# Will this change to a Trainium2 kernel pass its check?

The kernel runs 3 model parts in a row (tinyllama, hgrn, minicpm2) on the 8 cores of one Trainium2 chip. It is written with Tile and Bass and kept as a source tree under src/, which a build step joins into one file. The check builds it, runs it in the instruction-level simulator with the race detector on, and compares the outputs with a reference. The source before the change passes.

## The change

~~~diff
--- a/src/common/consts.py
+++ b/src/common/consts.py
@@ -35,9 +35,9 @@
     def __init__(self, kit):
         self.kit, self.rows, self.cols, self.used, self.at = kit, kit.take("vec_rows"), kit.take("vecs"), 0, {}
         kit.nc.vector.memset(self.rows[:], 0.0)
-    def add(self, name, src, n, width=P, own=False):
+    def add(self, name, src, n, width=P):
         self.at[name] = self.used
-        self.kit.stream.small(self.rows[self.used : self.used + n, 0:width], src.rearrange("(n w) -> n w", w=width), own)
+        self.kit.stream.small(self.rows[self.used : self.used + n, 0:width], src.rearrange("(n w) -> n w", w=width))
         self.used += n
     def add_copies(self, name, src, copies):
         self.at[name] = self.used
--- a/src/common/kit.py
+++ b/src/common/kit.py
@@ -18,10 +18,11 @@
     vectors: object = None
     kept: dict = field(default_factory=dict)
     def start(self):
-        self.pid = self.nc.gpsimd.partition_id()
         self.consts = Consts(self)
         self.vectors = Vectors(self)
         self.glu_ring = Ring(self.arena, "glu_both", "glu_act")
+    def find_core(self):
+        self.pid = self.nc.sync.partition_id()
     def take(self, name):
         return self.arena.take(name)
     def bank(self, ring, shape, **kw):
--- a/src/common/stream.py
+++ b/src/common/stream.py
@@ -6,28 +6,21 @@
 class Load:
     tile: object
     moves: tuple
-    own: bool = False
 class Stream:
     def __init__(self, tc):
         self.tc, self.nc, self.turn = tc, tc.nc, 0
         self.ring = [tc.alloc_semaphore(f"stream{i}") for i in range(RING)]
     def push(self, loads, after=None):
         for load in loads:
-            if load.own:
+            sem = self.ring[self.turn % RING]
+            self.turn += 1
+            with self.tc.tile_critical(name=f"load{self.turn}", done={(sem, 16 * len(load.moves)): [load.tile[:]]}) as section:
                 for out, src in load.moves:
-                    self.nc.gpsimd.dma_start(out=out, in_=src)
-            else:
-                self._send(load, after)
-    def _send(self, load, after):
-        sem = self.ring[self.turn % RING]
-        self.turn += 1
-        with self.tc.tile_critical(name=f"load{self.turn}", done={(sem, 16 * len(load.moves)): [load.tile[:]]}) as section:
-            for out, src in load.moves:
-                self.nc.sync.dma_start(out=out, in_=src).then_inc(sem, 16)
-        if after is not None:
-            self.tc.add_manual_dep(section, after.ins.name, SYNC, reason="leave the DMA engines to the exchange")
-    def small(self, out, src, own=False):
-        (self.nc.gpsimd if own else self.nc.sync).dma_start(out=out, in_=src)
+                    self.nc.sync.dma_start(out=out, in_=src).then_inc(sem, 16)
+            if after is not None:
+                self.tc.add_manual_dep(section, after.ins.name, SYNC, reason="leave the DMA engines to the exchange")
+    def small(self, out, src):
+        self.nc.sync.dma_start(out=out, in_=src)
 def whole(tile, src):
     return Load(tile, ((tile[:], src),))
 
--- a/src/hgrn/ffn.py
+++ b/src/hgrn/ffn.py
@@ -9,7 +9,7 @@
 def down_loads(kit):
     tile = kit.take("h_w_down.0")
     kit.kept["h_w_down"] = Weights(kit, "h_w_down", CORES * len(HID_TILES), 1, [tile])
-    return [Load(tile, ((tile[:], rows(kit.ins["hgrn_w_mdown"][:, kit.own_clipped(OWN, D)])),), own=True)]
+    return [Load(tile, ((tile[:], rows(kit.ins["hgrn_w_mdown"][:, kit.own_clipped(OWN, D)])),))]
 def gate_up(kit, c):
     gx_all, ss_all = kit.kept["h_feed"][c]
     rstd, hid = kit.take(f"h_rstd{c}"), kit.take(f"h_hid{c}")
--- a/src/hgrn/oproj.py
+++ b/src/hgrn/oproj.py
@@ -8,7 +8,7 @@
 def loads(kit):
     kit.kept["h_w_o"] = w = kit.take("h_w_o")
     src = kit.ins["hgrn_w_o"][:, kit.own_clipped(OWN, D)]
-    return [Load(w, ((w[:], rows(src, CT)),), own=True)]
+    return [Load(w, ((w[:], rows(src, CT)),))]
 def send(kit, c):
     got = kit.boxes.next(c)[0:CT]
     kit.line.gather(got, kit.kept["h_mixT"][c][:])
--- a/src/hgrn/vectors.py
+++ b/src/hgrn/vectors.py
@@ -2,7 +2,7 @@
 def add(kit):
     own = kit.own_clipped(OWN, D)
     for name in ("g_a", "b_o", "g_m"):
-        kit.vectors.add(f"h_{name}", kit.ins[f"hgrn_{name}"][own], 2, own=True)
+        kit.vectors.add(f"h_{name}", kit.ins[f"hgrn_{name}"][own], 2)
     for name in ("b_u", "b_f"):
         kit.vectors.add(f"h_{name}", kit.ins[f"hgrn_{name}"], 2, width=CT)
 
--- a/src/schedule.py
+++ b/src/schedule.py
@@ -45,19 +45,19 @@
     push(t_embed.loads(kit))
     kit.start()
     t_embed.small_loads(kit)
-    push(t_qkv.loads(kit) + t_oproj.loads(kit))
+    push(t_qkv.loads(kit))
+    kit.find_core()
+    push(t_oproj.loads(kit))
+def first_layer(kit):
+    push = kit.stream.push
+    t_embed.run(kit)
+    t_qkv.double_key(kit)
+    t_qkv.run(kit)
+    late = t_ffn.loads(kit)
+    push(late[:6])
     t_vectors.add(kit)
     h_vectors.add(kit)
     m_setup.vectors(kit)
-def first_layer(kit):
-    push = kit.stream.push
-    t_embed.run(kit)
-    t_qkv.run(kit)
-    late = t_ffn.loads(kit)
-    push(late[:6])
-    kit.vectors.finish()
-    h_project.biases(kit)
-    m_setup.matrices(kit)
     t_attention.start(kit)
     t_attention.scores(kit, 0)
     t_attention.scores(kit, 1)
@@ -67,6 +67,9 @@
     t_oproj.send(kit, 0)
     t_attention.mix(kit, 2)
     t_oproj.send(kit, 1)
+    kit.vectors.finish()
+    h_project.biases(kit)
+    m_setup.matrices(kit)
     for c in range(COUNT):
         mark = t_oproj.run(kit, c)
     push(late[6:] + t_ffn.down_loads(kit), after=mark)
--- a/src/tinyllama/oproj.py
+++ b/src/tinyllama/oproj.py
@@ -10,7 +10,7 @@
     kit.kept["t_w_o"] = w = Weights(kit, "t_w_o", KT, 1)
     kit.kept["t_x_own"] = x = kit.take("t_x_own")
     own = kit.ins["tinyllama_x"][:, kit.own(OWN)].rearrange("(j p) f -> p j f", p=HALF)
-    return [Load(x, ((x[:], own),), own=True), *w.loads((0, rows(kit.ins["tinyllama_w_o"])))]
+    return [*w.loads((0, rows(kit.ins["tinyllama_w_o"]))), Load(x, ((x[:], own),))]
 def send(kit, c):
     got = kit.boxes.next(c)
     kit.line.gather(got, kit.kept["t_mixT"][c][:])
--- a/src/tinyllama/plan.py
+++ b/src/tinyllama/plan.py
@@ -3,7 +3,6 @@
 from src.common.chunks import HALF, HALVES, TOKENS, WIDTH
 from src.common.types import BF16, CORES, F32, P
 from src.tinyllama.config import D, E, GU_PARTS, HEADS, HID, HID_TILES, KT, OWN, TILES
-QKV = HEADS * E + 3 * E
 PLAN = [
     *[Buf(f"t_x{j}", (P, D), BF16, "start", "start") for j in range(TILES)],
     Buf("norm_junk0", (P, D), BF16, "start", "start"),
@@ -12,7 +11,9 @@
     Buf("t_gain", (P, KT), F32, "start", "start"),
     Buf("t_fac", (P, TILES), F32, "start", "t_qkv"),
     Buf("t_hT", (P, KT, TOKENS), BF16, "start", "t_qkv"),
-    *weights.bufs("t_w_qkv", KT, QKV, 1, "start", "t_qkv"),
+    Buf("t_w_q", (P, KT, HEADS * E), BF16, "start", "t_qkv"),
+    *[Buf(f"t_w_{name}", (P, KT, E), BF16, "start", "t_qkv") for name in "kv"],
+    Buf("t_w_kk", (P, KT, 2 * E), BF16, "start", "t_qkv"),
     Buf("t_cos_tok", (P, TILES, 4, 32), BF16, "start", "t_qkv"),
     Buf("t_sin_tok", (P, TILES, 4, 32), BF16, "start", "t_qkv"),
     *[Buf(f"t_{name}", (P, TOKENS), BF16, "start", "t_qkv") for name in ("cos", "sin")],
--- a/src/tinyllama/qkv.py
+++ b/src/tinyllama/qkv.py
@@ -1,18 +1,21 @@
 from src.common import rope
 from src.common.matmul import accumulate
+from src.common.stream import whole
 from src.common.types import P
-from src.common.weights import Weights
 from src.tinyllama import embed
-from src.tinyllama.config import E, HEADS, KT, TILES
-Q = HEADS * E
+from src.tinyllama.config import E, KT, TILES
 def loads(kit):
-    kit.kept["t_w_qkv"] = w = Weights(kit, "t_w_qkv", KT, 1)
-    q, k, v = (kit.ins[f"tinyllama_w_{name}"].rearrange("(p k) n -> p k n", k=KT) for name in "qkv")
-    return w.loads((0, q), (Q, k), (Q + E, k), (Q + 2 * E, v))
+    kit.kept["t_w_qkv"] = {name: kit.take(f"t_w_{name}") for name in "kqv"}
+    return [whole(w, kit.ins[f"tinyllama_w_{name}"].rearrange("(p k) n -> p k n", k=KT)) for name, w in kit.kept["t_w_qkv"].items()]
+def double_key(kit):
+    once, twice = kit.kept["t_w_qkv"]["k"], kit.take("t_w_kk")
+    for d in range(2):
+        kit.nc.gpsimd.tensor_copy(twice[:, :, d * E : (d + 1) * E], once[:])
+    kit.kept["t_w_qkv"]["k"] = twice
 def run(kit):
     hT, w = kit.kept.pop("t_hT"), kit.kept.pop("t_w_qkv")
     cos, sin = kit.take("t_cos"), kit.take("t_sin")
-    keys = project(kit, hT, w, 2)
+    keys = project(kit, hT, w["k"], 0)
     embed.spread_factors(kit)
     for tok, out in zip(kit.kept.pop("t_tables"), (cos, sin)):
         rope.tables(kit, tok, out)
@@ -21,25 +24,25 @@
     def turn(m, ps, out, factors):
         return rope.turn(kit, ps[:], kit.take(f"t_raw{m}")[:], kit.take(f"t_tmp{m}")[:], cos[:], sin[:], out[:], factors[:])
     rest = turn(2, keys, k, plain)
-    low = project(kit, hT, w, 0)
+    low = project(kit, hT, w["q"], 0)
     rest()
     rest = turn(0, low, q0, scaled)
-    high = project(kit, hT, w, 1)
+    high = project(kit, hT, w["q"], 1)
     rest()
     rest = turn(1, high, q1, scaled)
-    values(kit, hT, w)
+    values(kit, hT, w["v"])
     rest()
     kit.kept["t_kqv"] = (k, (q0, q1), kit.kept.pop("t_v"))
 def project(kit, hT, w, m):
     ps = kit.bank("acc", [P, hT.shape[-1]])
-    accumulate(kit.nc, ps[:], [(w.at(k, m * P, P), hT[:, k, :]) for k in range(KT)])
+    accumulate(kit.nc, ps[:], [(w[:, k, m * P : (m + 1) * P], hT[:, k, :]) for k in range(KT)])
     return ps
 def values(kit, hT, w):
     nc = kit.nc
     v, fac = kit.take("t_v"), kit.kept.pop("t_fac")
     for j in range(TILES):
         ps = kit.bank("acc", [P, E])
-        accumulate(nc, ps[:], [(hT[:, k, j * P : (j + 1) * P], w.at(k, Q + 2 * E, E)) for k in range(KT)])
+        accumulate(nc, ps[:], [(hT[:, k, j * P : (j + 1) * P], w[:, k, :]) for k in range(KT)])
         nc.scalar.mul(v[:, j, :], ps[:], fac[:, j : j + 1])
     kit.kept["t_v"] = v
 
~~~

## Review

The diff moves partition_id from gpsimd to sync, moves the vector loads behind late[:6] in first_layer, and moves vectors.finish behind t_oproj.send. Starting from the schedule.py hunk: in what order do the pushes stand, and what calls lie around the moved ones?

~~~text
$ cat -n src/schedule.py | sed -n '1,80p'
1	from src.common import boxes, consts, outputs, steps, workspace
2	from src.common.arena import Arena
3	from src.common.banks import Banks
4	from src.common.chunks import COUNT
5	from src.common.evac import Evac
6	from src.common.exchange import Line
7	from src.common.kit import Kit
8	from src.common.outputs import Outputs
9	from src.common.stream import Stream
10	from src.common.types import PE
11	from src.hgrn import enter as h_enter
12	from src.hgrn import ffn as h_ffn
13	from src.hgrn import oproj as h_oproj
14	from src.hgrn import plan as h_plan
15	from src.hgrn import project as h_project
16	from src.hgrn import vectors as h_vectors
17	from src.minicpm2 import attention as m_attention
18	from src.minicpm2 import cache as m_cache
19	from src.minicpm2 import close as m_close
20	from src.minicpm2 import ffn as m_ffn
21	from src.minicpm2 import oproj as m_oproj
22	from src.minicpm2 import plan as m_plan
23	from src.minicpm2 import qkv as m_qkv
24	from src.minicpm2 import setup as m_setup
25	from src.tinyllama import attention as t_attention
26	from src.tinyllama import embed as t_embed
27	from src.tinyllama import ffn as t_ffn
28	from src.tinyllama import oproj as t_oproj
29	from src.tinyllama import plan as t_plan
30	from src.tinyllama import qkv as t_qkv
31	from src.tinyllama import vectors as t_vectors
32	def run(tc, ins, outs):
33	    plan = [*consts.PLAN, *workspace.PLAN, *boxes.PLAN, *outputs.PLAN, *t_plan.PLAN, *h_plan.PLAN, *m_plan.PLAN]
34	    with tc.sbuf_pool(name="arena", bufs=1) as sbuf, tc.psum_pool(name="banks", bufs=1) as psum:
35	        arena = Arena(sbuf, plan)
36	        mail = boxes.Boxes(arena)
37	        kit = Kit(tc, tc.nc, ins, outs, arena, Banks(psum), Stream(tc), mail, Line(tc, mail.all()))
38	        with tc.manual_schedule(engines={PE}):
39	            first_loads(kit)
40	            first_layer(kit)
41	            second_layer(kit)
42	            third_layer(kit)
43	def first_loads(kit):
44	    push = kit.stream.push
45	    push(t_embed.loads(kit))
46	    kit.start()
47	    t_embed.small_loads(kit)
48	    push(t_qkv.loads(kit) + t_oproj.loads(kit))
49	    t_vectors.add(kit)
50	    h_vectors.add(kit)
51	    m_setup.vectors(kit)
52	def first_layer(kit):
53	    push = kit.stream.push
54	    t_embed.run(kit)
55	    t_qkv.run(kit)
56	    late = t_ffn.loads(kit)
57	    push(late[:6])
58	    kit.vectors.finish()
59	    h_project.biases(kit)
60	    m_setup.matrices(kit)
61	    t_attention.start(kit)
62	    t_attention.scores(kit, 0)
63	    t_attention.scores(kit, 1)
64	    t_attention.mix(kit, 0)
65	    t_attention.scores(kit, 2)
66	    t_attention.mix(kit, 1)
67	    t_oproj.send(kit, 0)
68	    t_attention.mix(kit, 2)
69	    t_oproj.send(kit, 1)
70	    for c in range(COUNT):
71	        mark = t_oproj.run(kit, c)
72	    push(late[6:] + t_ffn.down_loads(kit), after=mark)
73	    wave = t_ffn.gate_up(kit, 0).wave_steps(4)
74	    steps.run(wave[:1])
75	    push(h_project.loads(kit) + h_oproj.loads(kit) + h_ffn.loads(kit))
76	    steps.run(wave[1:])
77	def second_layer(kit):
78	    push = kit.stream.push
79	    ahead = t_ffn.gate_up(kit, 1)
80	    ahead.block()
~~~

schedule.py lines 32-76 gave the order: kit.start stands at 46, vectors at 49-51, finish at 58, with PE on manual schedule at line 38. Following the consts.py hunk: for which phases do vec_rows and vecs live, and what does finish put on PE?

~~~text
$ cat -n src/common/consts.py | sed -n '1,80p'
1	from src.common.types import ALU, BF16, F32, P
2	from src.common.arena import Buf
3	MASKED = -1.0e30
4	PLAN = [
5	    Buf("ident", (P, P), BF16, "start", "end"),
6	    Buf("ident_f32", (P, P), F32, "start", "end"),
7	    Buf("mask", (P, P), BF16, "start", "t_attend"),
8	    Buf("turn", (P, P), BF16, "start", "m_attend"),
9	    Buf("ones_col", (P, 1), BF16, "start", "end"),
10	    Buf("minus_half", (P, 1), F32, "start", "end"),
11	    Buf("ones_rows", (8, P), F32, "start", "end"),
12	    Buf("vec_rows", (P, P), BF16, "start", "t_qkv"),
13	    Buf("vecs", (P, P), F32, "start", "end"),
14	]
15	class Consts:
16	    def __init__(self, kit):
17	        nc = kit.nc
18	        self.ident, self.mask, self.turn = kit.take("ident"), kit.take("mask"), kit.take("turn")
19	        self.ones_col, self.ones_rows = kit.take("ones_col"), kit.take("ones_rows")
20	        self.minus_half = kit.take("minus_half")
21	        nc.vector.memset(self.ones_rows[:], 1.0)
22	        nc.vector.memset(self.minus_half[:], -0.5)
23	        nc.gpsimd.memset(self.ident[:], 0.0)
24	        nc.gpsimd.affine_select(out=self.ident[:], in_=self.ident[:], compare_op=ALU.not_equal, fill=1.0, base=0, pattern=[[-1, P]], channel_multiplier=1)
25	        nc.gpsimd.memset(self.mask[:], 0.0)
26	        nc.gpsimd.affine_select(out=self.mask[:], in_=self.mask[:], compare_op=ALU.is_ge, fill=MASKED, base=0, pattern=[[-1, P]], channel_multiplier=1)
27	        self.ident_f32 = kit.take("ident_f32")
28	        nc.vector.tensor_copy(self.ident_f32[:], self.ident[:])
29	        nc.vector.memset(self.ones_col[:], 1.0)
30	        for half in (0, 64):
31	            lo, hi = slice(half, half + 32), slice(half + 32, half + 64)
32	            nc.vector.tensor_scalar_mul(self.turn[:, lo], self.ident[:, hi], -1.0)
33	            nc.vector.tensor_copy(self.turn[:, hi], self.ident[:, lo])
34	class Vectors:
35	    def __init__(self, kit):
36	        self.kit, self.rows, self.cols, self.used, self.at = kit, kit.take("vec_rows"), kit.take("vecs"), 0, {}
37	        kit.nc.vector.memset(self.rows[:], 0.0)
38	    def add(self, name, src, n, width=P, own=False):
39	        self.at[name] = self.used
40	        self.kit.stream.small(self.rows[self.used : self.used + n, 0:width], src.rearrange("(n w) -> n w", w=width), own)
41	        self.used += n
42	    def add_copies(self, name, src, copies):
43	        self.at[name] = self.used
44	        w = src.shape[-1]
45	        for i in range(copies):
46	            self.kit.stream.small(self.rows[self.used : self.used + 1, i * w : (i + 1) * w], src[:, :])
47	        self.used += 1
48	    def finish(self):
49	        ps = self.kit.bank("tr", [P, P], dtype=BF16)
50	        self.kit.nc.tensor.transpose(ps[:], self.rows[:], self.kit.consts.ident[:])
51	        self.kit.nc.vector.tensor_copy(self.cols[:], ps[:])
52	    def col(self, name, i=0, p=P):
53	        c = self.at[name] + i
54	        return self.cols[0:p, c : c + 1]
55	    def cols_of(self, name, n):
56	        c = self.at[name]
57	        return self.cols[:, c : c + n]
~~~

consts.py line 12 gives vec_rows the life start to t_qkv, while finish (48-51) transposes it on PE into a "tr" bank; the changed order does that after t_attention.mix. Following the arena import: how does arena.take place a Buf, and when is its slot reused?

~~~text
$ cat -n src/common/arena.py | sed -n '1,80p'
1	from dataclasses import dataclass
2	from concourse import mybir
3	from src.common.chunks import COUNT
4	from src.common.epochs import INDEX
5	ALIGN = 64
6	LIMIT = 207 * 1024
7	SMALL = 1024
8	@dataclass(frozen=True)
9	class Buf:
10	    name: str
11	    shape: tuple
12	    dtype: object
13	    born: str
14	    dies: str
15	    @property
16	    def bytes(self):
17	        n = mybir.dt.size(self.dtype)
18	        for extent in self.shape[1:]:
19	            n *= extent
20	        return -(-n // ALIGN) * ALIGN
21	    def meets(self, other):
22	        return INDEX[self.born] <= INDEX[other.dies] and INDEX[other.born] <= INDEX[self.dies]
23	def each(name, shape, dtype, born, dies):
24	    return [Buf(f"{name}{c}", shape, dtype, born, dies) for c in range(COUNT)]
25	def fit(order):
26	    at, top, placed = {}, 0, []
27	    for b in order:
28	        spot = 0
29	        for lo, hi in sorted((at[p.name], at[p.name] + p.bytes) for p in placed if p.meets(b)):
30	            if spot + b.bytes <= lo:
31	                break
32	            spot = max(spot, hi)
33	        at[b.name] = spot
34	        top = max(top, spot + b.bytes)
35	        placed.append(b)
36	    return at, top
37	def pack(bufs, rounds=600):
38	    order = sorted(bufs, key=lambda b: (b.bytes < SMALL, INDEX[b.born] - INDEX[b.dies], -b.bytes))
39	    large = sum(b.bytes >= SMALL for b in bufs)
40	    at, top = fit(order)
41	    seed = 1
42	    for _ in range(rounds):
43	        if top <= LIMIT:
44	            break
45	        seed = (seed * 1103515245 + 12345) % 2**31
46	        i, j = seed // 7 % large, seed // 7919 % large
47	        trial = list(order)
48	        trial.insert(j, trial.pop(i))
49	        found = fit(trial)
50	        if found[1] <= top:
51	            order, (at, top) = trial, found
52	    assert top <= LIMIT, f"the plan needs {top} bytes a partition"
53	    return at
54	class Arena:
55	    def __init__(self, pool, bufs):
56	        self.pool, self.bufs, self.at = pool, {b.name: b for b in bufs}, pack(bufs)
57	        assert len(self.bufs) == len(bufs), "two buffers of one name"
58	    def take(self, name):
59	        b = self.bufs.pop(name)
60	        return self.pool.tile(list(b.shape), b.dtype, name=name, offset=self.at[name])
61	    def again(self, name):
62	        b = self.bufs[name]
63	        return self.pool.tile(list(b.shape), b.dtype, name=name, offset=self.at[name])
64	    def take_chunks(self, name, count):
65	        return [self.take(f"{name}{i}") for i in range(count)]
~~~

The plan.py hunk adds t_w_q, t_w_k, t_w_v and t_w_kk with lives start to t_qkv. Following that hunk: which tinyllama tiles begin at t_attend or later and could take the bytes of vec_rows?

~~~text
$ cat -n src/tinyllama/plan.py | sed -n '1,70p'
1	from src.common import weights
2	from src.common.arena import Buf, each
3	from src.common.chunks import HALF, HALVES, TOKENS, WIDTH
4	from src.common.types import BF16, CORES, F32, P
5	from src.tinyllama.config import D, E, GU_PARTS, HEADS, HID, HID_TILES, KT, OWN, TILES
6	QKV = HEADS * E + 3 * E
7	PLAN = [
8	    *[Buf(f"t_x{j}", (P, D), BF16, "start", "start") for j in range(TILES)],
9	    Buf("norm_junk0", (P, D), BF16, "start", "start"),
10	    Buf("norm_junk1", (P, D), BF16, "start", "start"),
11	    Buf("t_gain_raw", (P, KT), BF16, "start", "start"),
12	    Buf("t_gain", (P, KT), F32, "start", "start"),
13	    Buf("t_fac", (P, TILES), F32, "start", "t_qkv"),
14	    Buf("t_hT", (P, KT, TOKENS), BF16, "start", "t_qkv"),
15	    *weights.bufs("t_w_qkv", KT, QKV, 1, "start", "t_qkv"),
16	    Buf("t_cos_tok", (P, TILES, 4, 32), BF16, "start", "t_qkv"),
17	    Buf("t_sin_tok", (P, TILES, 4, 32), BF16, "start", "t_qkv"),
18	    *[Buf(f"t_{name}", (P, TOKENS), BF16, "start", "t_qkv") for name in ("cos", "sin")],
19	    *[Buf(f"t_rstd_{name}", (P, TOKENS), F32, "t_qkv", "t_qkv") for name in "kq"],
20	    *[Buf(f"t_raw{m}", (P, TOKENS), BF16, "t_qkv", "t_qkv") for m in range(3)],
21	    *[Buf(f"t_tmp{m}", (P, TOKENS), BF16, "t_qkv", "t_qkv") for m in range(3)],
22	    *[Buf(name, (P, TOKENS), BF16, "t_qkv", "t_attend") for name in ("t_q0", "t_q1", "t_k")],
23	    Buf("t_v", (P, TILES, E), BF16, "t_qkv", "t_attend"),
24	    *[Buf(f"t_p{j}", (P, HEADS, (j + 1) * P), BF16, "t_attend", "t_attend") for j in range(TILES)],
25	    *[Buf(f"t_pT{j}", (P, j + 1, HEADS, P), BF16, "t_attend", "t_attend") for j in range(TILES)],
26	    *[Buf(f"t_{name}{j}", (P, HEADS), F32, "t_attend", "t_attend") for j in range(TILES) for name in ("top", "sum")],
27	    *each("t_mixT", (P, 2, WIDTH), BF16, "t_attend", "t_mix"),
28	    *weights.bufs("t_w_o", KT, OWN, 1, "start", "t_mix"),
29	    Buf("t_x_own", (HALF, TOKENS // HALF, OWN), BF16, "start", "t_mix"),
30	    *each("t_x1", (P, 2, WIDTH), F32, "t_mix", "h_project"),
31	    *each("t_sq", (P, 2, WIDTH), BF16, "t_mix", "t_mix"),
32	    *each("t_gx", (P, 2, WIDTH), BF16, "t_mix", "t_ffn"),
33	    *each("t_ss", (1, WIDTH), F32, "t_mix", "t_ffn"),
34	    *each("t_rstd_col", (HALF, HALVES), F32, "t_ffn", "t_ffn1"),
35	    *each("t_rstd", (P, WIDTH), F32, "t_ffn", "t_ffn1"),
36	    *weights.bufs("t_w_gate", KT, HID, GU_PARTS, "start", "t_ffn1"),
37	    *weights.bufs("t_w_up", KT, HID, GU_PARTS, "start", "t_ffn1"),
38	    *weights.bufs("t_w_down", CORES * len(HID_TILES), OWN, 2, "start", "h_project"),
39	    *each("t_hid", (P, len(HID_TILES), WIDTH), BF16, "t_ffn", "h_project"),
40	    *each("t_y", (P, 2, WIDTH), BF16, "t_ffn", "m_close"),
41	]
~~~

arena.py lines 58-60 place a tile at a fixed byte offset, and meets (21-22) lets vec_rows share bytes with a Buf born in t_attend; plan.py 24-26 list such Bufs. Following pool.tile(offset=...): where does the library decide what a tile over older bytes waits for?

~~~text
$ grep -rnE 'offset.*(overlap|tile)|overlap|stale|released|evict|alloc_order|pred_tile|use.after' lib/concourse/tile.py
(library or docs, not printed)
~~~

plan.py lines 24-27 show that t_attend tiles are t_p, t_pT, t_top, t_sum and t_mixT. Following t_attention in schedule.py lines 61-68: in which calls are these tiles taken and written relative to finish?

~~~text
$ cat -n src/tinyllama/attention.py | sed -n '1,80p'
1	from src.common import softmax
2	from src.common.chunks import COUNT, overlap
3	from src.common.evac import Evac
4	from src.common.matmul import accumulate
5	from src.common.types import BF16, P
6	from src.tinyllama.config import E, HEADS
7	def start(kit):
8	    kit.kept["t_mixT"] = kit.arena.take_chunks("t_mixT", COUNT)
9	def scores(kit, j):
10	    nc = kit.nc
11	    k, q, _ = kit.kept["t_kqv"]
12	    n = (j + 1) * P
13	    p, top, total = (kit.take(f"t_{name}{j}") for name in ("p", "top", "sum"))
14	    for h in range(HEADS):
15	        half = slice(E * (h % 2), E * (h % 2) + E)
16	        s = kit.bank("acc", [P, n])
17	        nc.tensor.matmul(s[:], q[h // 2][half, j * P : n], k[half, 0:n], start=True, stop=False)
18	        nc.tensor.matmul(s[:, j * P : n], kit.consts.ident[:], kit.consts.mask[:], start=False, stop=True)
19	        softmax.rows(kit, s[:], p[:, h, :], top[:, h : h + 1], total[:, h : h + 1], nc.vector)
20	    kit.kept[f"t_p{j}"] = p
21	def mix(kit, j):
22	    nc = kit.nc
23	    v, mixT, p, pT = kit.kept["t_kqv"][2], kit.kept["t_mixT"], kit.kept.pop(f"t_p{j}"), kit.take(f"t_pT{j}")
24	    evac = Evac(nc, "va")
25	    for h in range(HEADS):
26	        ps = kit.bank("tr", [P, j + 1, P], dtype=BF16)
27	        for i in range(j + 1):
28	            nc.tensor.transpose(ps[:, i, :], p[:, h, i * P : (i + 1) * P], kit.consts.ident[:])
29	        evac.copy(pT[:, :, h, :], ps[:])
30	    out = kit.bank("acc", [P, 2, P])
31	    for half in range(2):
32	        accumulate(nc, out[E * half : E * half + E], [(v[:, i, :], pT[:, i, half::2, :]) for i in range(j + 1)])
33	    for c, lo, hi, off in overlap(j * P, (j + 1) * P):
34	        nc.scalar.copy(mixT[c][:, :, lo:hi], out[:, :, off : off + hi - lo])
~~~

The grep of lib/concourse/tile.py pointed only to lines 78, 596, 751, 2147-2149 and 2724, none deciding a placed tile's release. attention.py lines 13 and 23 take t_p, t_top, t_sum and t_pT in scores and mix, before the moved finish. Continuing from arena.py line 60: which text rules placed offsets and an older tile's later access?

~~~text
$ grep -rnE 'offset=|[Oo]verlap.*(tile|slot|byte)|(tile|slot).*(overlap|stale|released|use.after)' docs
(library or docs, not printed)
~~~

The grep of docs/ pointed to docs/trainium-docs/programming-models/02-tile.md lines 48-71, where the first-write wait of an overlapping placed tile is described. Following that: if vec_rows shares bytes with a t_attend tile and finish reads it later on PE, is it a cycle, a refusal or a read of another tensor's bytes?

~~~text
$ cat -n docs/trainium-docs/programming-models/02-tile.md | sed -n '46,68p'
(library or docs, not printed)
~~~

For tiles placed with offset=, 02-tile.md line 48 has a tile's first write wait for the last use of tiles written earlier on its bytes, so a t_attend tile over vec_rows would wait for finish. Hazards: shared bytes of vec_rows, the core index on sync, banks of ring "tr", load semaphores. Following kit.pid in the diff: which users of the index remain on gpsimd?

~~~text
$ grep -rnE '\bpid\b|\.own\(|own_clipped|own=|partition_id|def own|EPOCHS|INDEX =|vectors\.finish|vectors\.col|\.cols\b' src
src/minicpm2/setup.py:11:    nc.vector.tensor_scalar_mul(rot[:], ident[:], kit.vectors.col("m_cos"))
src/minicpm2/setup.py:12:    nc.vector.scalar_tensor_tensor(rot[:], kit.consts.turn[:], kit.vectors.col("m_sin"), rot[:], ALU.mult, ALU.add)
src/minicpm2/ffn.py:25:    nc.vector.tensor_mul(gx[:], x1[:], kit.vectors.cols_of("m_g_m", KT).unsqueeze(2).to_broadcast([P, KT, B]))
src/minicpm2/qkv.py:34:    nc.vector.tensor_mul(xg[:], x, kit.vectors.cols_of("m_g_a", KT).unsqueeze(2).to_broadcast([P, KT, B]))
src/schedule.py:58:    kit.vectors.finish()
src/common/kit.py:21:        self.pid = self.nc.gpsimd.partition_id()
src/common/kit.py:29:    def own(self, width):
src/common/kit.py:30:        return bass.ds(self.pid * width, width)
src/common/kit.py:31:    def own_clipped(self, width, total):
src/common/kit.py:32:        return bass.ds(smin(self.pid * width, total - width), width)
src/common/stream.py:29:    def small(self, out, src, own=False):
src/common/epochs.py:19:INDEX = {name: i for i, name in enumerate(ORDER)}
src/common/consts.py:36:        self.kit, self.rows, self.cols, self.used, self.at = kit, kit.take("vec_rows"), kit.take("vecs"), 0, {}
src/common/consts.py:38:    def add(self, name, src, n, width=P, own=False):
src/common/consts.py:51:        self.kit.nc.vector.tensor_copy(self.cols[:], ps[:])
src/common/consts.py:54:        return self.cols[0:p, c : c + 1]
src/common/consts.py:57:        return self.cols[:, c : c + n]
src/tinyllama/oproj.py:12:    own = kit.ins["tinyllama_x"][:, kit.own(OWN)].rearrange("(j p) f -> p j f", p=HALF)
src/tinyllama/oproj.py:13:    return [Load(x, ((x[:], own),), own=True), *w.loads((0, rows(kit.ins["tinyllama_w_o"])))]
src/tinyllama/oproj.py:31:        nc.vector.tensor_scalar_mul(gx[:, j, :], ps[:, j, :], kit.vectors.col("t_g_m", j))
src/hgrn/project.py:12:    kit.nc.vector.tensor_scalar(half[:], kit.vectors.cols[0:CT, c : c + 2], SHIFT, 0.5, ALU.add, ALU.mult)
src/hgrn/project.py:43:    nc.vector.scalar_tensor_tensor(feed[:, 0], pre[:, 1, :], kit.vectors.col("h_b_u", m, CT), lose[:, 0], ALU.add, ALU.mult)
src/hgrn/vectors.py:3:    own = kit.own_clipped(OWN, D)
src/hgrn/vectors.py:5:        kit.vectors.add(f"h_{name}", kit.ins[f"hgrn_{name}"][own], 2, own=True)
src/hgrn/enter.py:10:        nc.vector.tensor_scalar_mul(gy[:, j, :], y[:, j, :], kit.vectors.col("h_g_a", j))
src/hgrn/ffn.py:12:    return [Load(tile, ((tile[:], rows(kit.ins["hgrn_w_mdown"][:, kit.own_clipped(OWN, D)])),), own=True)]
src/hgrn/oproj.py:10:    src = kit.ins["hgrn_w_o"][:, kit.own_clipped(OWN, D)]
src/hgrn/oproj.py:11:    return [Load(w, ((w[:], rows(src, CT)),), own=True)]
src/hgrn/oproj.py:25:        nc.vector.scalar_tensor_tensor(x1[:, j, :], ps[:, j, :], kit.vectors.col("h_b_o", j), y[:, j, :], ALU.add, ALU.add)
src/hgrn/oproj.py:26:        nc.vector.tensor_scalar_mul(gx[:, j, :], x1[:, j, :], kit.vectors.col("h_g_m", j))
~~~

Each own-slice use printed (oproj.py 12, hgrn vectors 3, hgrn ffn 12, hgrn oproj 10) goes through Load or small, which the diff puts on nc.sync behind find_core, so that hazard closes. Continuing from arena.py fit (25-36): which other Bufs, born at start or in tinyllama or hgrn phases, shape the place of vec_rows?

~~~text
$ grep -rnE '(Buf|each|bufs)\((f"|name|"(h_|m_|[a-hj-lnp-su-z])).*"(start|t_[a-z0-9]+|h_[a-z0-9]+)", |def bufs|ORDER' src
src/minicpm2/plan.py:8:    *weights.bufs("m_k_sb", B, POS_TILES * E, CACHE_PARTS, "h_project", "h_ffn"),
src/minicpm2/plan.py:9:    Buf("m_v_sb", (P, B, POS_TILES * E), BF16, "h_ffn", "m_attend"),
src/minicpm2/plan.py:10:    Buf("m_kT", (P, PAIRS, ROW), BF16, "h_mix", "m_attend"),
src/minicpm2/plan.py:11:    Buf("m_w_once", (P, KT, (G + 2) * E), BF16, "h_mix", "h_ffn"),
src/minicpm2/plan.py:12:    Buf("m_w_qkv", (P, KT, QKV), BF16, "h_ffn", "m_qkv"),
src/minicpm2/plan.py:13:    Buf("m_w_o", (E, G, D), BF16, "h_ffn", "m_mix"),
src/minicpm2/plan.py:14:    *weights.bufs("m_w_gate", KT, HID, 1, "h_close", "m_ffn"),
src/minicpm2/plan.py:15:    *weights.bufs("m_w_up", KT, HID, 1, "h_close", "m_ffn"),
src/minicpm2/plan.py:16:    Buf("m_w_down", (P, HID_TILES, D), BF16, "h_close", "m_ffn"),
src/minicpm2/plan.py:17:    Buf("m_rot", (P, P), BF16, "start", "m_qkv"),
src/minicpm2/plan.py:18:    Buf("m_pick", (P, E), BF16, "start", "m_mix"),
src/minicpm2/plan.py:19:    Buf("m_spread", (B, HEADS), BF16, "start", "m_attend"),
src/minicpm2/plan.py:20:    Buf("m_qb", (P, (PAIRS + 1) * HEADS), BF16, "h_ffn", "m_attend"),
src/minicpm2/plan.py:33:    Buf("m_diag", (HEADS, 2, HEADS), BF16, "h_ffn", "m_attend"),
src/common/outputs.py:4:PLAN = [b for layer in range(2) for b in each(f"y_tok{layer}_", (HALF, HALVES, 2 * P), BF16, "h_close", "m_close")]
src/common/epochs.py:1:ORDER = (
src/common/epochs.py:19:INDEX = {name: i for i, name in enumerate(ORDER)}
src/common/consts.py:12:    Buf("vec_rows", (P, P), BF16, "start", "t_qkv"),
src/common/consts.py:13:    Buf("vecs", (P, P), F32, "start", "end"),
src/common/weights.py:8:def bufs(name, k, n, parts, born, dies, p=P):
src/common/boxes.py:6:    *[Buf(f"box{c}{i}", (P, CORES * 2 * WIDTH), BF16, "start", "end") for c in range(COUNT) for i in range(2)],
src/common/boxes.py:7:    *[Buf(f"row_box{c}{i}", (CORES, WIDTH), F32, "start", "end") for c in range(COUNT) for i in range(2)],
src/common/boxes.py:8:    Buf("hid_box", (P, CORES * HID_TILES * WIDTH), BF16, "start", "end"),
src/common/workspace.py:6:    *[Buf(f"glu_both{i}", (P, 2, WIDTH), F32, "start", "end") for i in range(RING)],
src/common/workspace.py:7:    *[Buf(f"glu_act{i}", (P, WIDTH), F32, "start", "end") for i in range(RING)],
src/tinyllama/plan.py:8:    *[Buf(f"t_x{j}", (P, D), BF16, "start", "start") for j in range(TILES)],
src/tinyllama/plan.py:9:    Buf("norm_junk0", (P, D), BF16, "start", "start"),
src/tinyllama/plan.py:10:    Buf("norm_junk1", (P, D), BF16, "start", "start"),
src/tinyllama/plan.py:18:    *[Buf(f"t_{name}", (P, TOKENS), BF16, "start", "t_qkv") for name in ("cos", "sin")],
src/tinyllama/plan.py:19:    *[Buf(f"t_rstd_{name}", (P, TOKENS), F32, "t_qkv", "t_qkv") for name in "kq"],
src/tinyllama/plan.py:20:    *[Buf(f"t_raw{m}", (P, TOKENS), BF16, "t_qkv", "t_qkv") for m in range(3)],
src/tinyllama/plan.py:21:    *[Buf(f"t_tmp{m}", (P, TOKENS), BF16, "t_qkv", "t_qkv") for m in range(3)],
src/tinyllama/plan.py:22:    *[Buf(name, (P, TOKENS), BF16, "t_qkv", "t_attend") for name in ("t_q0", "t_q1", "t_k")],
src/tinyllama/plan.py:24:    *[Buf(f"t_p{j}", (P, HEADS, (j + 1) * P), BF16, "t_attend", "t_attend") for j in range(TILES)],
src/tinyllama/plan.py:25:    *[Buf(f"t_pT{j}", (P, j + 1, HEADS, P), BF16, "t_attend", "t_attend") for j in range(TILES)],
src/tinyllama/plan.py:26:    *[Buf(f"t_{name}{j}", (P, HEADS), F32, "t_attend", "t_attend") for j in range(TILES) for name in ("top", "sum")],
src/hgrn/plan.py:8:    *weights.bufs("h_w_yuf", KT, 3 * CH, 1, "t_attend", "h_mix"),
src/hgrn/plan.py:9:    Buf("h_w_o", (CT, 2 * CORES, OWN), BF16, "t_attend", "h_mix"),
src/hgrn/plan.py:10:    *weights.bufs("h_w_gate", KT, HID, 1, "t_attend", "h_ffn"),
src/hgrn/plan.py:11:    *weights.bufs("h_w_up", KT, HID, 1, "t_attend", "h_ffn"),
(58 lines in all)
~~~

The printed part of the list shows boxes and minicpm2 and hgrn weights: h_w_yuf, h_w_o, h_w_gate and h_w_up are born at t_attend (hgrn plan 8-11), so they too may lie on the bytes of vec_rows. Continuing from meets (arena.py 21): what are the phase order and the extents that size these Bufs?

~~~text
$ grep -rnE '^(\(?[A-Z][A-Z_0-9]*, )*[A-Z][A-Z_0-9]* = [^\[]|^    "[a-z_0-9]+",|    return \[Buf' src
src/minicpm2/config.py:2:B = 24
src/minicpm2/config.py:3:PAIRS = 12
src/minicpm2/config.py:4:D = 1536
src/minicpm2/config.py:5:KT = 12
src/minicpm2/config.py:6:G = 3
src/minicpm2/config.py:7:E = 64
src/minicpm2/config.py:8:PAST = 640
src/minicpm2/config.py:9:POS_TILES = 5
src/minicpm2/config.py:10:CACHE_PARTS = 4
src/minicpm2/config.py:11:HEADS = B * G
src/minicpm2/config.py:12:HID = 480
src/minicpm2/config.py:13:HID_TILES = 4
src/minicpm2/config.py:14:SCALE = 0.125
src/minicpm2/config.py:15:DEPTH = 0.194
src/minicpm2/config.py:16:OWNERS = 6
src/minicpm2/config.py:17:SHARDS = {
src/minicpm2/plan.py:5:ROW = PAST + 1
src/minicpm2/plan.py:6:QKV = G * 2 * E + 2 * E + E
src/minicpm2/ffn.py:8:SKIP = (HID_TILES - 1) * P - STARTS[-1]
src/minicpm2/qkv.py:8:Q, K = G * 2 * E, 2 * E
src/common/arena.py:5:ALIGN = 64
src/common/arena.py:6:LIMIT = 207 * 1024
src/common/arena.py:7:SMALL = 1024
src/common/arena.py:24:    return [Buf(f"{name}{c}", shape, dtype, born, dies) for c in range(COUNT)]
src/common/banks.py:2:BANK_BYTES = 2048
src/common/banks.py:3:RINGS = {"acc": (0, 1, 2, 3, 4, 5), "wide": (0, 2, 4), "tr": (6, 7)}
src/common/stream.py:3:RING = 24
src/common/stream.py:4:SYNC = mybir.DependencyInfo(mybir.DependencyClass.Sync, mybir.DependencyReason.DATA)
src/common/epochs.py:1:ORDER = (
src/common/epochs.py:2:    "start",
src/common/epochs.py:3:    "t_qkv",
src/common/epochs.py:4:    "t_attend",
src/common/epochs.py:5:    "t_mix",
src/common/epochs.py:6:    "t_ffn",
src/common/epochs.py:7:    "t_ffn1",
src/common/epochs.py:8:    "h_project",
src/common/epochs.py:9:    "h_mix",
src/common/epochs.py:10:    "h_ffn",
src/common/epochs.py:11:    "h_close",
src/common/epochs.py:12:    "m_qkv",
(95 lines in all)
~~~

ORDER puts start, t_qkv, t_attend, t_mix in that sequence, and LIMIT is 211968 bytes; the printed part shows minicpm2's extents, but not those of tinyllama and hgrn. Continuing from the Bufs in tinyllama and hgrn plans: what numbers size them, so that fit can be followed far enough to say which t_attend tile, a hgrn weight or t_p or t_pT, may lie on vec_rows?

~~~text
$ grep -rnE '^(KT|HID|HID_TILES|CH|CT|TOKENS|WIDTH|COUNT|HALF|HALVES|OWN|TILES|HEADS|D|GU_PARTS|RING|CORES|HID_TILES|[A-Z]+, [A-Z, ]+) = |HID_TILES import|import.*HID_TILES|Buf\(.*parts|"h_w_|"h_[a-z_]+[^"]*", .*"(start|t_[a-z0-9]+)",' src
src/minicpm2/config.py:4:D = 1536
src/minicpm2/config.py:5:KT = 12
src/minicpm2/config.py:11:HEADS = B * G
src/minicpm2/config.py:12:HID = 480
src/minicpm2/config.py:13:HID_TILES = 4
src/minicpm2/plan.py:4:from src.minicpm2.config import B, CACHE_PARTS, D, E, G, HEADS, HID, HID_TILES, KT, PAIRS, PAST, POS_TILES
src/minicpm2/ffn.py:6:from src.minicpm2.config import B, D, HID, HID_TILES, KT
src/minicpm2/qkv.py:8:Q, K = G * 2 * E, 2 * E
src/common/stream.py:3:RING = 24
src/common/chunks.py:1:TOKENS = 384
src/common/chunks.py:2:COUNT = 2
src/common/chunks.py:3:WIDTH = TOKENS // COUNT
src/common/chunks.py:4:HALF = 96
src/common/chunks.py:5:HALVES = WIDTH // HALF
src/common/weights.py:9:    return [Buf(f"{name}.{i}", (p, b - a, n), BF16, born, dies) for i, (a, b) in enumerate(part_sizes(k, parts))]
src/common/boxes.py:4:HID_TILES = 8
src/common/workspace.py:4:RING = 2
src/common/types.py:3:ALU, ACT, AX = mybir.AluOpType, mybir.ActivationFunctionType, mybir.AxisListType
src/common/types.py:4:PE, SP = mybir.EngineType.PE, mybir.EngineType.SP
src/common/types.py:6:CORES = 8
src/tinyllama/config.py:2:D = 2048
src/tinyllama/config.py:3:KT = 16
src/tinyllama/config.py:4:HEADS = 4
src/tinyllama/config.py:6:HID = 704
src/tinyllama/config.py:7:OWN = 256
src/tinyllama/config.py:8:HID_TILES = ((0, 128), (128, 128), (256, 128), (384, 128), (512, 128), (640, 64))
src/tinyllama/config.py:9:TILES = 3
src/tinyllama/config.py:11:GU_PARTS = 4
src/tinyllama/plan.py:5:from src.tinyllama.config import D, E, GU_PARTS, HEADS, HID, HID_TILES, KT, OWN, TILES
src/tinyllama/ffn.py:5:from src.tinyllama.config import D, GU_PARTS, HID_TILES, KT
src/hgrn/config.py:2:D = 1536
src/hgrn/config.py:3:KT = 12
src/hgrn/config.py:5:OWN = 256
src/hgrn/config.py:6:CH = 192
src/hgrn/config.py:7:CT = 96
src/hgrn/config.py:8:HID = 512
src/hgrn/config.py:9:HID_TILES = tuple((i * 128, 128) for i in range(4))
src/hgrn/project.py:7:    kit.kept["h_w_yuf"] = w = Weights(kit, "h_w_yuf", KT, 1)
src/hgrn/project.py:26:    w = kit.kept["h_w_yuf"]
src/hgrn/plan.py:5:from src.hgrn.config import CH, CT, D, HID, HID_TILES, KT, OWN
(57 lines in all)
~~~

The rest of hgrn/plan.py was cut off. Following fit, vec_rows likely lies at 184320-184576, inside t_pT2 at 181760-184832. Slots and exchange order in sync's queue and semaphore reuse in the 24-entry ring were not opened and stay open. Does the check stop on a wait cycle between t_pT2 and vec_rows?

## Verdict

1. The change moves the core index and own-slice loads to sync, splits the QKV weights, and moves Vectors.finish behind all three mix calls. vec_rows still dies at t_qkv (consts.py 12).
2. Core index: each printed own user goes through Load or small, behind find_core. This hazard is closed.
3. Before, finish (schedule.py 58) read vec_rows ahead of attention, so a tile on its bytes waited for an earlier PE instruction.
4. Placement by fit: 52224 bytes of whole-run Bufs, t_w_down to 76800, hgrn weights to 123392, t_w_gate and t_w_up to 168448, t_w_o to 176640, t_x_own to 178688. Then t_p2 takes 178688-181760 and t_pT2 181760-184832. norm_junk1 ends at 182784; t_cos and t_sin (768 each) reach 184320; vec_rows takes the next 256, inside t_pT2. This placement is only likely, since some hgrn Bufs were not printed.
5. Now mix(2)'s evac.copy (attention.py 29) writes t_pT2 first and must wait for the last use of vec_rows (02-tile.md 48), the transpose in finish (consts.py 50).
6. PE is on manual order (schedule.py 38). The matmuls of mix(2) (attention.py 32) read t_pT2 and stand ahead of that transpose. Copy waits for transpose, transpose for matmuls, matmuls for copy: a cycle.
7. Total memory likely fits: this placement stays below 211968. Bank ring "tr" shifts by one turn. Load semaphores and the sync queue remain open, weighed lower.

Forecast: deadlock.

## The check

~~~text
tile_stack_tinyllama_hgrn_minicpm2.py: 46 modules, 1443 lines
E   concourse.bass_interp.DeadlockException: Deadlock detected!
E   Tile h_w_down.0_1426 (needed by I-3148, InstRemoteWaitInc from src/common/stream.py:17) is waiting for a slot of tag 'offset=123392 bytes=16384 bufs=1 align_bytes=32' of pool 'arena' (bufs=1); live tiles on the bytes of that tag's free slots: t_w_gate.0_434, t_w_gate.1_435, t_w_gate.2_436.
E   Tile m_k_sb.1_1428 (needed by I-3158, InstRemoteWaitInc from src/common/stream.py:17) is waiting for a slot of tag 'offset=172800 bytes=3840 bufs=1 align_bytes=32' of pool 'arena' (bufs=1); live tiles on the bytes of that tag's free slots: t_w_o.0_179.
E   Tile m_qb_1923 (needed by I-1924, InstMemset from src/minicpm2/setup.py:19) is waiting for a slot of tag 'offset=116288 bytes=1888 bufs=1 align_bytes=32' of pool 'arena' (bufs=1); live tiles on the bytes of that tag's free slots: h_w_o_865.
E   Tile m_diag_1925 (needed by I-1926, InstMemset from src/minicpm2/setup.py:19) is waiting for a slot of tag 'offset=122816 bytes=288 bufs=1 align_bytes=32' of pool 'arena' (bufs=1); live tiles on the bytes of that tag's free slots: h_w_o_865.
E   Tile m_w_gate.0_2417 (needed by I-3188, InstRemoteWaitInc from src/common/stream.py:17) is waiting for a slot of tag 'offset=84032 bytes=11520 bufs=1 align_bytes=32' of pool 'arena' (bufs=1); live tiles on the bytes of that tag's free slots: h_w_gate.0_866, h_w_up.0_867.
E   Tile m_w_o_2416 (needed by I-3183, InstRemoteWaitInc from src/common/stream.py:17) is waiting for a slot of tag 'offset=107072 bytes=9216 bufs=1 align_bytes=32' of pool 'arena' (bufs=1); live tiles on the bytes of that tag's free slots: h_w_o_865, h_w_yuf.0_864.
E   Tile m_w_up.0_2418 (needed by I-3193, InstRemoteWaitInc from src/common/stream.py:17) is waiting for a slot of tag 'offset=95552 bytes=11520 bufs=1 align_bytes=32' of pool 'arena' (bufs=1); live tiles on the bytes of that tag's free slots: h_w_up.0_867, h_w_yuf.0_864.
E   Tile t_pT2_620 (needed by I-625, InstTensorCopy from src/common/evac.py:8) is waiting for a slot of tag 'offset=181760 bytes=3072 bufs=1 align_bytes=32' of pool 'arena' (bufs=1); live tiles on the bytes of that tag's free slots: vec_rows_153.
E   Tile tr45_631 (needed by I-632, InstMatmult from src/tinyllama/attention.py:28) is waiting for a slot of tag 'offset=14336 bytes=2048 bufs=1 align_bytes=32' of pool 'banks' (bufs=1); all of that tag's slots are held by tr43_621.
E   Tile m_w_once_1431 (needed by I-3173, InstRemoteWaitInc from src/common/stream.py:17) is waiting for a slot of tag 'offset=189440 bytes=7680 bufs=1 align_bytes=32' of pool 'arena' (bufs=1); live tiles on the bytes of that tag's free slots: t_hid0_798, t_hid1_1067, t_mixT1_483, t_v_374.
E   If the tiles on a line above must be live at the same time, raise bufs= for their tag or give some of them another tag.
E   If tiles on the same bytes must be live at the same time, give one of them other bytes, for example with offset= or a larger ring window.
Core 0 deadlocked waiting for tile slot h_w_down.0_1426 (space=SB, bytes=2097152, tag=Some("offset=123392 bytes=16384 bufs=1 align_bytes=32_arena_95")) in I-3148
Core 0 deadlocked waiting for tile slot m_k_sb.1_1428 (space=SB, bytes=491520, tag=Some("offset=172800 bytes=3840 bufs=1 align_bytes=32_arena_95")) in I-3158
Core 0 deadlocked waiting for tile slot m_qb_1923 (space=SB, bytes=241664, tag=Some("offset=116288 bytes=1888 bufs=1 align_bytes=32_arena_95")) in I-1924
Core 0 deadlocked waiting for tile slot m_diag_1925 (space=SB, bytes=36864, tag=Some("offset=122816 bytes=288 bufs=1 align_bytes=32_arena_95")) in I-1926
Core 0 deadlocked waiting for tile slot m_w_gate.0_2417 (space=SB, bytes=1474560, tag=Some("offset=84032 bytes=11520 bufs=1 align_bytes=32_arena_95")) in I-3188
Core 0 deadlocked waiting for tile slot m_w_o_2416 (space=SB, bytes=1179648, tag=Some("offset=107072 bytes=9216 bufs=1 align_bytes=32_arena_95")) in I-3183
Core 0 deadlocked waiting for tile slot m_w_up.0_2418 (space=SB, bytes=1474560, tag=Some("offset=95552 bytes=11520 bufs=1 align_bytes=32_arena_95")) in I-3193
Core 0 deadlocked waiting for tile slot t_pT2_620 (space=SB, bytes=393216, tag=Some("offset=181760 bytes=3072 bufs=1 align_bytes=32_arena_95")) in I-625
Core 0 deadlocked waiting for tile slot tr45_631 (space=PSUM, bytes=262144, tag=Some("offset=14336 bytes=2048 bufs=1 align_bytes=32_banks_98")) in I-632
Core 0 deadlocked waiting for tile slot t_pT2_620 (space=SB, bytes=393216, tag=Some("offset=181760 bytes=3072 bufs=1 align_bytes=32_arena_95")) in I-630
Core 0 deadlocked waiting for tile slot m_w_once_1431 (space=SB, bytes=983040, tag=Some("offset=189440 bytes=7680 bufs=1 align_bytes=32_arena_95")) in I-3173
(cores stuck: [0]; every core's waits and its program are in check.log)
1 failed
~~~

## Finding the cause

The check stopped at the build, and it names the cycle's tile: t_pT2 at offset 181760 with 3072 bytes waits for live tile vec_rows, needed by I-625 from src/common/evac.py:8. With the life of vec_rows in consts.py 12 extended to the phase of the moved finish, does the build order the copy, and does the kernel then pass?

consts.py line 12 lets vec_rows die at t_qkv, so meets and fit in arena.py give its bytes to a Buf born at t_attend. The change moves kit.vectors.finish() in schedule.py behind t_oproj.send(kit, 1), so the transpose of vec_rows (consts.py 50) follows mix(2) on PE, which is on manual order. The copy into t_pT2 waits for that transpose, the matmuls of mix(2) (attention.py 32) wait for the copy, and the transpose stands behind them. The tr45 slot wait and the later tile waits are likely consequences. The moved finish set it off, without a longer life for vec_rows.

~~~diff
--- a/src/common/consts.py
+++ b/src/common/consts.py
@@ -9,7 +9,7 @@
     Buf("ones_col", (P, 1), BF16, "start", "end"),
     Buf("minus_half", (P, 1), F32, "start", "end"),
     Buf("ones_rows", (8, P), F32, "start", "end"),
-    Buf("vec_rows", (P, P), BF16, "start", "t_qkv"),
+    Buf("vec_rows", (P, P), BF16, "start", "t_attend"),
     Buf("vecs", (P, P), F32, "start", "end"),
 ]
 class Consts:
~~~

The check likely passes: with a life through t_attend, vec_rows meets t_p and t_pT, so fit places them on separate bytes, the copy into t_pT2 no longer waits for finish, and 256 more bytes in t_attend likely stay below LIMIT. The moved loads and finish stay where the change put them.

~~~text
tile_stack_tinyllama_hgrn_minicpm2.py: 46 modules, 1443 lines
Relative error of output 0 in the simulator: 4.725e-03
Relative error of output 1 in the simulator: 6.317e-03
Relative error of output 2 in the simulator: 6.108e-03
1 passed
~~~

## Why

The change moves kit.vectors.finish() in src/schedule.py behind the three t_attention.mix calls, while src/common/consts.py still ends vec_rows at t_qkv. The build's message shows t_pT2, offset 181760, waiting on live vec_rows. By 02-tile.md, the first write of a tile placed with offset= is held until tiles written before on its bytes are used for the last time; here evac.copy in mix(2) waits for finish's transpose. PE, in manual order, has mix(2)'s matmuls ahead of that transpose, and they read t_pT2: a cycle, and the build deadlocks. Extending the life of vec_rows to t_attend, with no other edit, made the check pass. In these runs, finish ahead of attention held with vec_rows ending at t_qkv; finish behind the mix calls failed with that life and held with one to t_attend.

Read before the verdict: src/schedule.py:1-80, src/common/consts.py:1-80, src/common/arena.py:1-80, src/tinyllama/plan.py:1-70, src/tinyllama/attention.py:1-80, docs/trainium-docs/programming-models/02-tile.md:46-68.
